# Will this change to a Trainium2 kernel pass its check?

The kernel runs 3 model parts in a row (beit, qwen317, starcoder3) on the 8 cores of one Trainium2 chip. It is written with Tile and Bass and kept as a source tree under src/, which a build step joins into one file. The check builds it, runs it in the instruction-level simulator with the race detector on, and compares the outputs with a reference. The source before the change passes.

## The change

~~~diff
--- a/src/beit/ln1.py
+++ b/src/beit/ln1.py
@@ -1,6 +1,6 @@
 from src.beit import fold, load
 from src.beit.config import FT, TILES
-from src.common import clock, stream
+from src.common import clock, consts, stream
 from src.common.counts import ROOT_LN1, STAT_LN1
 from src.common.kit import ACT, ADD, MUL, SUB
 SEMS = ("l_z", "l_st", "l_hn", "l_tr", "l_ev", "l_qk", "l_v", "l_qe", "l_ve")
@@ -45,6 +45,8 @@
         if i < TILES:
             nc.wait_ge(s["stat"], STAT_LN1 + i + 1)
             nc.activation(k.sb("b_rs")[:, i : i + 1], k.sb("b_mv")[:, i, 1:2], ACT.Sqrt, bias=k.sb("eps6")[:]).then_inc(s["root"], 1)
+        if i == 0:
+            consts.loads(k, nc, 1, 3)
         if i != 1 and i <= TILES:
             n = max(i - 1, 0)
             nc.wait_ge(s["l_tr"], n + 1)
--- a/src/beit/load.py
+++ b/src/beit/load.py
@@ -2,7 +2,7 @@
 from src.beit.config import ORDER, SLOT, TILES
 from src.common.consts import VECS, column
 from src.common.kit import ADD, MUL
-WQKV, BV, TOEP, WO, WUP, FILL, SMALL, WDOWN, END = 2, 8, 9, 10, 12, 13, 18, 25, 26
+WQKV, BV, TOEP, WO, WUP, SMALL, FILL, WDOWN, END = 2, 8, 9, 10, 12, 13, 20, 25, 26
 X = (0, 1, 5, 6, 7)
 SEMS = ("b_pre", "b_ga")
 MIXED = (("a_in", 80),)
@@ -16,18 +16,19 @@
     out.append((k.sb("b_toep")[:], bass.AP(bias[:, :].tensor, 0, [[1, 128], [1279, 2], [1, 1152]]), None))
     wo = rows(k, "beit_w_o")
     out += [(k.sb("b_wo")[:, j : j + 4, :], wo[:, j : j + 4, :], None) for j in (0, 4)]
-    out.append((k.sb("b_wup")[:], rows(k, "beit_w_up"), None))
-    assert len(out) == FILL
+    assert len(out) == WUP
     return out
 def loads(k, pid):
     x = k.ins["beit_x"]
-    out = [(k.sb(name)[:], k.ins[src][:].partition_broadcast(80), None) for name, src in (("b_bo", "beit_b_o"), ("b_lsa", "beit_ls_a"))]
+    out = [(k.sb("b_wup")[:], rows(k, "beit_w_up"), None)]
+    out += [(k.sb(name)[:], k.ins[src][:].partition_broadcast(80), None) for name, src in (("b_bo", "beit_b_o"), ("b_lsa", "beit_ls_a"))]
     for i in ORDER:
         a = SLOT[i]
         out.append((k.sb("b_xown")[a * 16 : (a + 1) * 16, :], x[bass.ds(pid * 16 + i * 128, 16), :], None))
-    out.append((k.sb("b_wdown")[:], rows(k, "beit_w_down"), MIXED))
-    assert len(out) == END - SMALL
+    assert len(out) == FILL - WUP
     return out
+def down_load(k):
+    return [(k.sb("b_wdown")[:], rows(k, "beit_w_down"), (("l_qe", 3 * TILES), ("l_ve", TILES)))]
 def by_eight(w):
     return w.rearrange("(p j) c -> p j c", j=8)
 def gains(k, engine):
--- a/src/beit/mlp.py
+++ b/src/beit/mlp.py
@@ -12,6 +12,7 @@
     if g == 0:
         clock.spin(k, 3, 10)
         stream.landed(k, nc, load.WUP)
+        nc.wait_ge(s["q_gain"], 2)
     nc.wait_ge(s[f"h_in{g}"], exchange.LANDED)
     for m in range(MT):
         if g:
--- a/src/beit/plan.py
+++ b/src/beit/plan.py
@@ -7,7 +7,7 @@
     folded, _ = stack(W1 + 35_328, ("b_wf", (128, 3, 8, 128), BF), ("b_bvb", (128, 128), F32), ("b_vrow", (1, 128), F32), ("b_one", (1, 128), F32),
                       ("b_kb", (128, 1), F32))
     weights2, _ = stack(ACTS + 40_960, ("b_p", (128, 3, 640), BF))
-    packs, _ = stack(ACTS + 55_296, ("vec_rows0", (128, 128), BF), ("vec_rows1", (128, 128), BF), ("vec_rows2", (128, 128), BF))
+    packs, _ = stack(ACTS + 55_296, ("vec_rows0", (128, 128), BF), ("vec_rows1", (128, 128), BF))
     first, _ = stack(ACTS, ("b_x", (128, 5, 1024), BF), ("b_hT", (128, 8, 640), BF))
     attn, end = stack(ACTS + 20_480, ("b_qT", (128, 2, 640), BF), ("b_kT", (128, 640), BF), ("b_v", (128, 5, 128), BF),
                       ("b_pT", (128, 2, 640), BF), ("b_mix", (128, 5, 128), BF), ("b_gb", (128, 2, 8), BF), ("b_g32", (128, 8), F32))
--- a/src/common/consts.py
+++ b/src/common/consts.py
@@ -7,7 +7,7 @@
 )
 WIDTH = tuple(sum(n for _, n in pack) for pack in PACKS)
 SEMS = ("c_pool", "c_d", "c_v0", "c_v1", "c_v2", "c_p")
-VECS = (7, 8, 9)
+VECS = (7, 8, 12)
 PLACE = ((3, 600), (2, 0), (2, 64))
 MASKED = -1e30
 def rows():
@@ -22,11 +22,12 @@
                 return k.sb(f"vecs{p}")[:, at + j : at + j + n]
             at += count
     raise KeyError(name)
-def loads(k, engine, p):
+def loads(k, engine, p, first=0, last=None):
     at = 0
-    for name, n in PACKS[p]:
+    for m, (name, n) in enumerate(PACKS[p]):
         src = k.ins[name][:].rearrange("(j f) -> j f", f=128)
-        engine.dma_start(out=k.sb(f"vec_rows{p}")[at : at + n, :], in_=src).then_inc(k.sem[f"c_v{p}"], 16)
+        if first <= m and (last is None or m < last):
+            engine.dma_start(out=k.sb(f"vec_rows{p}")[at : at + n, :], in_=src).then_inc(k.sem[f"c_v{p}"], 16)
         at += n
 def pool(k):
     nc, s = k.nc.gpsimd, k.sem["c_pool"]
@@ -44,7 +45,7 @@
 def turned(k, p):
     return k.bank_bf(PLACE[p][0])[:, PLACE[p][1] : PLACE[p][1] + WIDTH[p]]
 def vecs_dve(k, p):
-    k.nc.vector.wait_ge(k.sem["c_p"], 3 if p else 1)
+    k.nc.vector.wait_ge(k.sem["c_p"], p + 1)
     k.nc.vector.tensor_copy(k.sb(f"vecs{p}")[:], turned(k, p)).then_inc(k.sem["c_d"], 1)
 def dve_late(k):
     nc, s, ident = k.nc.vector, k.sem, k.sb("ident")
@@ -52,7 +53,7 @@
     nc.tensor_copy(k.sb("ident32")[:], ident[:]).then_inc(s["c_d"], 1)
     with k.nc.allow_low_precision("sums of zeros and one 1 are exact"):
         nc.tensor_reduce(k.sb("pick")[:], ident[:].rearrange("p (r q) -> p q r", q=16), axis=FREE, op=ADD).then_inc(s["c_d"], 1)
-    nc.wait_ge(s["c_d"], 11)
+    nc.wait_ge(s["c_d"], 10)
     nc.tensor_copy(k.sb("spread")[:, 112:128], k.sb("pick")[:]).then_inc(s["c_d"], 1)
 def pe(k, p):
     nc, s, n = k.nc.tensor, k.sem, WIDTH[p]
--- a/src/qwen/load.py
+++ b/src/qwen/load.py
@@ -1,25 +1,25 @@
-from src.beit.load import END as BEIT_END, FILL, MIXED, SMALL, rows
+from src.beit.load import END as BEIT_END, FILL, MIXED, WDOWN as BEIT_WDOWN, rows
 from src.common.kit import MUL
 WQ = FILL
 WKV = WQ + 1
-WO = BEIT_END + 2
-WDOWN = WO + 3
+WO = BEIT_END + 1
+WDOWN = WO + 4
 END = WDOWN + 6
-GATE_UP = (WKV + 2, WKV + 3, BEIT_END, BEIT_END + 1, WO + 1, WO + 2)
+GATE_UP = (WKV + 2, WKV + 3, BEIT_END, WO + 1, WO + 2, WO + 3)
 SEMS = ("q_small_in", "q_gain")
 def gate_up(k, c, n, credits):
     return k.sb("q_wgu")[:, c, :, n * 256 : (n + 1) * 256], rows(k, f"qwen317_w_{('gate', 'up')[n]}")[:, :, c * 256 : (c + 1) * 256], credits
 def first_loads(k):
     out = [(k.sb("q_wqkv")[:, :, lo : lo + n], rows(k, f"qwen317_w_{name}"), None) for name, lo, n in (("q", 0, 256), ("k", 256, 128), ("v", 384, 128))]
     out += [gate_up(k, 0, 0, None), gate_up(k, 0, 1, None)]
-    assert len(out) == SMALL - FILL
+    assert len(out) == BEIT_WDOWN - FILL
     return out
 def loads(k):
     normed, handed, joined = (("h_in1", 16),), (("y_in1", 16), ("ss_in1", 16)), (("h2_in0", 16),)
-    out = [gate_up(k, 1, 0, MIXED), gate_up(k, 1, 1, MIXED), (k.sb("q_wo")[:], rows(k, "qwen317_w_o"), normed),
+    out = [gate_up(k, 1, 0, MIXED), (k.sb("q_wo")[:], rows(k, "qwen317_w_o"), normed), gate_up(k, 1, 1, handed),
            gate_up(k, 2, 0, handed), gate_up(k, 2, 1, handed)]
     down = rows(k, "qwen317_w_down")
-    out += [(k.sb("q_wdown")[:, m, :], down[:, m, :], handed if m < 3 else joined) for m in range(6)]
+    out += [(k.sb("q_wdown")[:, m, :], down[:, m, :], handed if m < 2 else joined) for m in range(6)]
     assert len(out) == END - BEIT_END
     return out
 def small_sp(k):
@@ -30,10 +30,10 @@
         k.nc.sync.dma_start(out=k.sb("q_gnrow")[0:1, n * 128 : (n + 1) * 128], in_=k.ins[f"qwen317_g_{name}"][:].unsqueeze(0)).then_inc(s, 16)
 def gains_pe(k):
     k.nc.tensor.wait_ge(k.sem["q_small_in"], 64)
-    k.nc.tensor.matmul(k.bank(6)[:, 0:256], k.sb("ones")[0:1, :], k.sb("q_gnrow")[0:1, :], start=True, stop=True).then_inc(k.sem["q_gain"], 1)
+    k.nc.tensor.matmul(k.bank(2)[:, 256:512], k.sb("ones")[0:1, :], k.sb("q_gnrow")[0:1, :], start=True, stop=True).then_inc(k.sem["q_gain"], 1)
 def gains_dve(k):
     k.nc.vector.wait_ge(k.sem["q_gain"], 1)
-    k.nc.vector.tensor_copy(k.sb("q_gn")[:].rearrange("p n c -> p (n c)"), k.bank(6)[:, 0:256]).then_inc(k.sem["q_gain"], 1)
+    k.nc.vector.tensor_copy(k.sb("q_gn")[:].rearrange("p n c -> p (n c)"), k.bank(2)[:, 256:512]).then_inc(k.sem["q_gain"], 1)
 def tables_pool(k):
     nc, cs, gn, tab = k.nc.gpsimd, k.sb("q_cs"), k.sb("q_gn"), k.sb("q_tab")
     nc.wait_ge(k.sem["o_d"], 13)
--- a/src/qwen/plan.py
+++ b/src/qwen/plan.py
@@ -13,7 +13,7 @@
     attn2, _ = stack(W1, ("q_opart", (128, 2, 2048), BF))
     attn3, end = stack(ACTS + 45_568, ("b_hg", (128, 2, 256), BF), ("q_mixT", (128, 2, 2, 128), BF))
     attn4, end = stack(ACTS + 49_152, ("q_tab", (128, 2, 4, 3, 64), F32))
-    gains, _ = stack(ACTS + 56_064, ("q_gnrow", (1, 256), BF))
+    rows, _ = stack(W2 + 73_728, ("vec_rows2", (128, 128), BF), ("q_gnrow", (1, 256), BF))
     wide = [row for name in ("q_h_all", "q_h2_all") for row in stack(ACTS, (f"{name}0", (128, 8, 256), BF))[0] + stack(ACTS + 33_792, (f"{name}1", (128, 8, 256), BF))[0]]
     recv, _ = stack(ACTS + 4_096, ("q_recv_o", (128, 2, 2048), BF))
     recv2, _ = stack(W2, ("q_recv", (128, 2, 2048), BF))
@@ -24,5 +24,5 @@
                       *mlp.ROWS, ("r_sq", (128, 2, 256), F32), ("r_g", (128, 2, 384), F32), ("r_tok", (128, 2, 64), F32), ("r_rs", (128, 2, 16), F32),
                       ("s_mom", (128, 2, 48), F32), ("s_h", (128, 2, 384), BF))
     assert end <= ACTS + 58_880, end - ACTS
-    return weights + early + attn + attn2 + attn3 + attn4 + gains + recv + recv2 + wide + inputs + tok + part + acts
+    return weights + early + attn + attn2 + attn3 + attn4 + rows + recv + recv2 + wide + inputs + tok + part + acts
 
--- a/src/sections/first.py
+++ b/src/sections/first.py
@@ -18,9 +18,9 @@
     b_ln1.pe(k)
     b_attn.pe(k)
     consts.pe(k, 1)
+    b_oproj.pe(k)
     consts.pe(k, 2)
     q_load.gains_pe(k)
-    b_oproj.pe(k)
     b_mlp.up_pe(k, 0)
     b_mlp.down_pe(k, 0)
     b_mlp.down_pe(k, 1)
@@ -54,6 +54,7 @@
 def act(k):
     b_load.gains(k, k.nc.scalar)
     consts.loads(k, k.nc.scalar, 0)
+    consts.loads(k, k.nc.scalar, 1, 0, 3)
     b_ln1.act(k)
     b_attn.act(k)
     b_oproj.act(k)
@@ -88,11 +89,11 @@
     b_ln1.dve(k)
     b_attn.dve(k)
     consts.vecs_dve(k, 1)
-    consts.vecs_dve(k, 2)
     consts.dve_late(k)
     b_load.small_dve(k)
+    b_oproj.dve(k)
     q_load.gains_dve(k)
-    b_oproj.dve(k)
+    consts.vecs_dve(k, 2)
     b_mlp.down_dve(k, 0)
     b_mlp.down_dve(k, 1)
     for a in (0, 1):
@@ -125,8 +126,8 @@
 def pool(k):
     consts.pool(k)
     b_fold.scale_pool(k)
+    b_oproj.residual_pool(k)
     b_attn.pool(k)
-    b_oproj.residual_pool(k)
     b_oproj.pool(k)
     q_load.tables_pool(k)
     b_mlp.down_pool(k, 0)
@@ -145,10 +146,10 @@
     q_oproj.empty_pool(k, 1)
 def sp(k):
     stream.issue(k, b_load.first_loads(k), 0)
+    stream.issue(k, b_load.loads(k, k.nc.sync.partition_id()), b_load.WUP)
     stream.issue(k, q_load.first_loads(k), b_load.FILL)
-    consts.loads(k, k.nc.sync, 1)
+    stream.issue(k, b_load.down_load(k), b_load.WDOWN)
+    q_load.small_sp(k)
     consts.loads(k, k.nc.sync, 2)
-    q_load.small_sp(k)
-    stream.issue(k, b_load.loads(k, k.nc.sync.partition_id()), b_load.SMALL)
     stream.issue(k, q_load.loads(k), b_load.END, b_load.END)
 
~~~

## Review

The diff moves loads, packs and q_gnrow between queues and places. It edits src/sections/first.py on each engine. What is the order on PE and ACT in that file, around the moved calls?

~~~text
$ cat -n src/sections/first.py | sed -n '1,80p'
1	from src.beit import attn as b_attn
2	from src.beit import fold as b_fold
3	from src.beit import ln1 as b_ln1
4	from src.beit import load as b_load
5	from src.beit import mlp as b_mlp
6	from src.beit import oproj as b_oproj
7	from src.beit import tail as b_tail
8	from src.common import clock, consts, stream
9	from src.qwen import attn as q_attn
10	from src.qwen import load as q_load
11	from src.qwen import oproj as q_oproj
12	from src.qwen import qkv as q_qkv
13	def pe(k):
14	    k.nc.tensor.wait_ge(k.sem["c_pool"], 4)
15	    clock.spin(k, 3, 6)
16	    consts.pe(k, 0)
17	    clock.spin(k, 2, 3)
18	    b_ln1.pe(k)
19	    b_attn.pe(k)
20	    consts.pe(k, 1)
21	    consts.pe(k, 2)
22	    q_load.gains_pe(k)
23	    b_oproj.pe(k)
24	    b_mlp.up_pe(k, 0)
25	    b_mlp.down_pe(k, 0)
26	    b_mlp.down_pe(k, 1)
27	    b_mlp.up_pe(k, 1, lambda m: m % 2 and b_tail.reduce_pe(k, m // 2))
28	    b_tail.square_pe(k, 0)
29	    b_tail.square_pe(k, 1)
30	    b_mlp.down_pe(k, 2)
31	    q_qkv.pe(k, 0, 0, 16)
32	    q_qkv.pe(k, 1, 0, 8)
33	    q_attn.turn_pe(k, 0)
34	    q_qkv.pe(k, 1, 8, 12)
35	    q_attn.scores_pe(k, 0)
36	    q_qkv.pe(k, 1, 12, 16)
37	    b_mlp.down_pe(k, 3)
38	    q_attn.weights_pe(k, 0)
39	    q_attn.mix_pe(k, 0)
40	    q_oproj.pe(k, 0, 0, 2)
41	    q_attn.turn_pe(k, 1)
42	    q_oproj.pe(k, 0, 2, 4)
43	    q_attn.scores_pe(k, 1)
44	    b_mlp.down_pe(k, 4)
45	    q_attn.weights_pe(k, 1)
46	    q_attn.mix_pe(k, 1)
47	    q_oproj.sum_pe(k, 0)
48	    q_oproj.pe(k, 1, 0, 2)
49	    q_oproj.square_pe(k, 0)
50	    q_oproj.pe(k, 1, 2, 4)
51	    b_tail.late_pe(k)
52	    for a in range(5):
53	        b_tail.rows_pe(k, a)
54	def act(k):
55	    b_load.gains(k, k.nc.scalar)
56	    consts.loads(k, k.nc.scalar, 0)
57	    b_ln1.act(k)
58	    b_attn.act(k)
59	    b_oproj.act(k)
60	    b_mlp.up_act(k, 0)
61	    b_mlp.down_act(k, 0)
62	    b_mlp.down_act(k, 1)
63	    b_mlp.up_act(k, 1, 0, 2)
64	    b_tail.square_act(k, 0)
65	    b_mlp.up_act(k, 1, 2, 4)
66	    b_tail.square_act(k, 1)
67	    b_tail.square_out(k, 0)
68	    b_tail.square_out(k, 1)
69	    k.warm("Sqrt", 5)
70	    b_mlp.down_act(k, 2)
71	    q_qkv.root_act(k, 0)
72	    q_qkv.root_act(k, 1)
73	    q_qkv.empty_act(k, 0)
74	    q_attn.soft_act(k, 0)
75	    b_mlp.down_act(k, 3)
76	    q_qkv.empty_act(k, 1)
77	    q_oproj.empty_act(k, 0)
78	    q_attn.soft_act(k, 1)
79	    b_mlp.down_act(k, 4)
80	    k.warm("Sqrt", 2)
~~~

PE order was consts.pe 1, consts.pe 2, gains_pe, then b_oproj.pe at lines 20-23; the change puts oproj between the packs. The diff also changes the c_d wait from 11 to 10 and the c_p wait to p + 1. Who increments c_p, c_d and c_v, and which banks do the pack transposes take in consts.py?

~~~text
$ cat -n src/common/consts.py | sed -n '1,75p'
1	from concourse import mybir
2	from src.common.kit import ADD, BF, F32, FREE
3	PACKS = (
4	    (("beit_b_q", 1), ("beit_b_k", 1)),
5	    (("beit_g_m", 8), ("beit_b_m", 8), ("beit_b_up", 4), ("beit_b_down", 8), ("beit_ls_m", 8)),
6	    (("qwen317_g_a", 16), ("qwen317_g_m", 16), ("starcoder3_g_m", 24), ("starcoder3_b_m", 24), ("starcoder3_b_up", 6)),
7	)
8	WIDTH = tuple(sum(n for _, n in pack) for pack in PACKS)
9	SEMS = ("c_pool", "c_d", "c_v0", "c_v1", "c_v2", "c_p")
10	VECS = (7, 8, 9)
11	PLACE = ((3, 600), (2, 0), (2, 64))
12	MASKED = -1e30
13	def rows():
14	    return [("ident", (128, 128), BF), ("flip", (128, 128), BF), ("pick", (128, 16), BF), ("spread", (128, 240), BF), ("ident32", (128, 128), F32), ("ones", (128, 128), BF),
15	            *((f"vecs{p}", (128, w), F32) for p, w in enumerate(WIDTH)),
16	            ("mask", (128, 128), BF), ("warm", (128, 8), F32), ("ones32", (128, 1), F32), ("twos32", (128, 1), F32), ("eps6", (128, 1), F32), ("eps5", (128, 1), F32)]
17	def column(k, name, j, n=1):
18	    for p, pack in enumerate(PACKS):
19	        at = 0
20	        for other, count in pack:
21	            if other == name:
22	                return k.sb(f"vecs{p}")[:, at + j : at + j + n]
23	            at += count
24	    raise KeyError(name)
25	def loads(k, engine, p):
26	    at = 0
27	    for name, n in PACKS[p]:
28	        src = k.ins[name][:].rearrange("(j f) -> j f", f=128)
29	        engine.dma_start(out=k.sb(f"vec_rows{p}")[at : at + n, :], in_=src).then_inc(k.sem[f"c_v{p}"], 16)
30	        at += n
31	def pool(k):
32	    nc, s = k.nc.gpsimd, k.sem["c_pool"]
33	    for name in ("ident", "flip", "mask"):
34	        nc.memset(k.sb(name)[:], 0.0).then_inc(s, 1)
35	    differ, least = mybir.AluOpType.not_equal, mybir.AluOpType.is_ge
36	    for n, (name, step, base, op, fill) in enumerate((("ident", -1, 0, differ, 1.0), ("flip", 1, -127, differ, 1.0), ("mask", -1, 0, least, MASKED))):
37	        t = k.sb(name)[:]
38	        nc.wait_ge(s, n + 1)
39	        nc.affine_select(out=t, in_=t, pattern=[[step, 128]], compare_op=op, fill=fill, base=base, channel_multiplier=1).then_inc(s, 1)
40	def dve(k):
41	    nc, s = k.nc.vector, k.sem
42	    for name, value in (("eps6", 1e-6), ("eps5", 1e-5), ("ones", 1.0), ("ones32", 1.0), ("twos32", 2.0), ("spread", 0.0)):
43	        nc.memset(k.sb(name)[:], value).then_inc(s["c_d"], 1)
44	def turned(k, p):
45	    return k.bank_bf(PLACE[p][0])[:, PLACE[p][1] : PLACE[p][1] + WIDTH[p]]
46	def vecs_dve(k, p):
47	    k.nc.vector.wait_ge(k.sem["c_p"], 3 if p else 1)
48	    k.nc.vector.tensor_copy(k.sb(f"vecs{p}")[:], turned(k, p)).then_inc(k.sem["c_d"], 1)
49	def dve_late(k):
50	    nc, s, ident = k.nc.vector, k.sem, k.sb("ident")
51	    nc.wait_ge(s["c_pool"], 4)
52	    nc.tensor_copy(k.sb("ident32")[:], ident[:]).then_inc(s["c_d"], 1)
53	    with k.nc.allow_low_precision("sums of zeros and one 1 are exact"):
54	        nc.tensor_reduce(k.sb("pick")[:], ident[:].rearrange("p (r q) -> p q r", q=16), axis=FREE, op=ADD).then_inc(s["c_d"], 1)
55	    nc.wait_ge(s["c_d"], 11)
56	    nc.tensor_copy(k.sb("spread")[:, 112:128], k.sb("pick")[:]).then_inc(s["c_d"], 1)
57	def pe(k, p):
58	    nc, s, n = k.nc.tensor, k.sem, WIDTH[p]
59	    nc.wait_ge(s["c_pool"], 4)
60	    nc.wait_ge(s[f"c_v{p}"], 16 * len(PACKS[p]))
61	    nc.transpose(turned(k, p), k.sb(f"vec_rows{p}")[0:n, :], k.sb("ident")[0:n, 0:n]).then_inc(s["c_p"], 1)
~~~

In consts.py, c_d runs six memsets, vecs0 (7), then after the change vecs1 (8), ident32 (9), pick (10), spread (11), vecs2 (12), if no other increments exist. Which lines of src/ wait on or increment c_d, c_p, c_v, use VECS, q_gain, q_small_in, or the l_qe and l_ve counts?

~~~text
$ grep -rnE 'c_d"|c_p"|c_v|VECS|q_gain|q_small_in|"l_qe"|"l_ve"|column\(|landed\(' src
src/qwen/mlp.py:13:        stream.landed(k, nc, load.GATE_UP[2 * c])
src/qwen/mlp.py:14:        stream.landed(k, nc, load.GATE_UP[2 * c + 1])
src/qwen/load.py:9:SEMS = ("q_small_in", "q_gain")
src/qwen/load.py:26:    s = k.sem["q_small_in"]
src/qwen/load.py:32:    k.nc.tensor.wait_ge(k.sem["q_small_in"], 64)
src/qwen/load.py:33:    k.nc.tensor.matmul(k.bank(6)[:, 0:256], k.sb("ones")[0:1, :], k.sb("q_gnrow")[0:1, :], start=True, stop=True).then_inc(k.sem["q_gain"], 1)
src/qwen/load.py:35:    k.nc.vector.wait_ge(k.sem["q_gain"], 1)
src/qwen/load.py:36:    k.nc.vector.tensor_copy(k.sb("q_gn")[:].rearrange("p n c -> p (n c)"), k.bank(6)[:, 0:256]).then_inc(k.sem["q_gain"], 1)
src/qwen/load.py:40:    nc.wait_ge(k.sem["q_gain"], 2)
src/qwen/qkv.py:20:                stream.landed(k, nc, n)
src/qwen/oproj.py:12:        stream.landed(k, nc, load.WO)
src/qwen/oproj.py:56:    gain = rows.each_token(column(k, "qwen317_g_m", 0, FT), FT)
src/common/stream.py:14:def landed(k, engine, n):
src/common/mlp.py:48:                stream.landed(k, nc, M.down_load + m)
src/common/consts.py:9:SEMS = ("c_pool", "c_d", "c_v0", "c_v1", "c_v2", "c_p")
src/common/consts.py:10:VECS = (7, 8, 9)
src/common/consts.py:17:def column(k, name, j, n=1):
src/common/consts.py:29:        engine.dma_start(out=k.sb(f"vec_rows{p}")[at : at + n, :], in_=src).then_inc(k.sem[f"c_v{p}"], 16)
src/common/consts.py:43:        nc.memset(k.sb(name)[:], value).then_inc(s["c_d"], 1)
src/common/consts.py:47:    k.nc.vector.wait_ge(k.sem["c_p"], 3 if p else 1)
src/common/consts.py:48:    k.nc.vector.tensor_copy(k.sb(f"vecs{p}")[:], turned(k, p)).then_inc(k.sem["c_d"], 1)
src/common/consts.py:52:    nc.tensor_copy(k.sb("ident32")[:], ident[:]).then_inc(s["c_d"], 1)
src/common/consts.py:54:        nc.tensor_reduce(k.sb("pick")[:], ident[:].rearrange("p (r q) -> p q r", q=16), axis=FREE, op=ADD).then_inc(s["c_d"], 1)
src/common/consts.py:55:    nc.wait_ge(s["c_d"], 11)
src/common/consts.py:56:    nc.tensor_copy(k.sb("spread")[:, 112:128], k.sb("pick")[:]).then_inc(s["c_d"], 1)
src/common/consts.py:60:    nc.wait_ge(s[f"c_v{p}"], 16 * len(PACKS[p]))
src/common/consts.py:61:    nc.transpose(turned(k, p), k.sb(f"vec_rows{p}")[0:n, :], k.sb("ident")[0:n, 0:n]).then_inc(s["c_p"], 1)
src/beit/tail.py:53:        op = nc.tensor_tensor(rows.tiles(out[:, n, :]), rows.tiles(k.sb("b_y0T")[:, a, :]), rows.each_token(column(k, "qwen317_g_a", 8 * n, 8), 8), MUL)
src/beit/mlp.py:14:        stream.landed(k, nc, load.WUP)
src/beit/mlp.py:28:        nc.activation(k.sb(f"b_hidT{g}")[:, m, :], k.bank(m)[:, 0 : (hi - lo) * 128], ACT.Gelu_apprx_tanh, bias=column(k, "beit_b_up", m)).then_inc(s["u_g"], 1)
src/beit/mlp.py:34:        stream.landed(k, nc, load.WDOWN)
src/beit/attn.py:14:    nc.wait_ge(s["l_qe"], 3 * TILES)
src/beit/attn.py:15:    nc.wait_ge(s["l_ve"], TILES)
src/beit/attn.py:16:    stream.landed(k, nc, load.TOEP)
src/beit/fold.py:4:from src.common.consts import VECS, column
src/beit/fold.py:10:        stream.landed(k, engine, load.WQKV + m)
src/beit/fold.py:48:    nc.wait_ge(s["c_d"], VECS[0])
src/beit/fold.py:49:    nc.tensor_scalar(k.sb("b_q8")[:], k.bank(3)[:, 0:1], column(k, "beit_b_q", 0), 0.125, ADD, MUL).then_inc(s["w_d"], 1)
src/beit/fold.py:50:    nc.tensor_scalar(k.sb("b_kb")[:], k.bank(3)[:, 1:2], column(k, "beit_b_k", 0), 0.0, ADD, ADD).then_inc(s["w_d"], 1)
src/beit/fold.py:55:    stream.landed(k, nc, load.BV)
(60 lines in all)
~~~

The diff also moves gains into bank 2, columns 256 to 512, and leaves the transposes of packs 1 and 2 in bank 2. Which lines of src/beit name a bank, so that a user of bank 2 between oproj and the MLP can be found?

~~~text
$ grep -rnE 'bank(_bf)?\(' src/beit
src/beit/tail.py:11:    rows.add_up(k, k.bank(4 + a), k.sb("b_recv")[:, a, :], FT).then_inc(s["t_p"], 1)
src/beit/tail.py:17:        mm = rows.add_up(k, k.bank(0)[:, (a - EARLY) * 128 : (a - EARLY + 1) * 128], k.sb("b_recv")[:, a, :], FT)
src/beit/tail.py:23:    nc.tensor_tensor(k.sb("b_ylate")[:], k.bank(0)[:, 0 : n * 128].rearrange("p (a j q) -> p a j q", a=n, q=16), scale, MUL).then_inc(s["t_d"], 1)
src/beit/tail.py:31:    nc.tensor_tensor(tmp, k.bank(4 + a)[:, 0:128].rearrange("p (j q) -> p j q", q=16), scale, MUL).then_inc(s["t_d"], 1)
src/beit/tail.py:42:        mm = nc.matmul(k.bank(4 + a)[0:16, 0:1], k.sb("b_ysq")[:, a, j * 16 : (j + 1) * 16], k.sb("ones")[:, 0:1], start=j == 0, stop=j == FT - 1)
src/beit/tail.py:47:    nc.activation(k.sb("q_ss")[:, a : a + 1], k.bank(4 + a)[0:16, 0:1], ACT.Copy).then_inc(s["t_a"], 1)
src/beit/tail.py:67:    nc.transpose(k.bank_bf(1 + a % 2)[:, 0:128], k.sb("b_y0T")[:, a, :], k.sb("ident")[:]).then_inc(s["t_p"], 1)
src/beit/tail.py:71:    nc.activation(k.sb("b_y0")[:, a, :], k.bank_bf(1 + a % 2)[:, 0:128], ACT.Copy).then_inc(s["t_a"], 1)
src/beit/mlp.py:21:            mm = nc.matmul(k.bank(m)[:, 0 : (hi - lo) * 128], k.sb("b_wup")[:, j, m * 128 : (m + 1) * 128], rhs, start=j == 0, stop=j == FT - 1)
src/beit/mlp.py:28:        nc.activation(k.sb(f"b_hidT{g}")[:, m, :], k.bank(m)[:, 0 : (hi - lo) * 128], ACT.Gelu_apprx_tanh, bias=column(k, "beit_b_up", m)).then_inc(s["u_g"], 1)
src/beit/mlp.py:44:            mm = nc.matmul(k.bank(PAIR[a] + n), k.sb(f"b_hidT{g}")[:, m, t * 128 : (t + 1) * 128], k.sb("b_wdown")[:, m, n * 512 : (n + 1) * 512], start=m == 0, stop=m == MT - 1)
src/beit/mlp.py:51:    nc.tensor_copy(k.sb("b_part")[:, a, 0:512], k.bank(PAIR[a])).then_inc(s["d_ed"], 1)
src/beit/mlp.py:57:    nc.activation(k.sb("b_part")[:, a, 512:1024], k.bank(PAIR[a] + 1), ACT.Copy).then_inc(s["d_ea"], 1)
src/beit/attn.py:24:            tr = nc.transpose(k.bank_bf(6)[:, c * 128 : (c + 1) * 128], p[:, u % DEPTH, c * 128 : (c + 1) * 128], k.sb("ident")[:])
src/beit/attn.py:33:            mm = nc.matmul(k.bank(7)[:, 0:64], pT[:, u % 2, c * 128 : (c + 1) * 128], v[:, c, head : head + 64], start=c == 0, stop=c == TILES - 1)
src/beit/attn.py:43:    return k.bank(2 * (u % DEPTH), 2)
src/beit/attn.py:58:                nc.tensor_copy(k.sb("b_pT")[:, u % 2, :], k.bank_bf(6)[:, 0:640]).then_inc(s["a_pd"], 1)
src/beit/attn.py:72:            nc.activation(k.sb("b_pT")[:, 1, :], k.bank_bf(6)[:, 0:640], ACT.Copy).then_inc(s["a_pa"], 1)
src/beit/attn.py:77:            nc.activation(k.sb("b_mix")[:, n // 2, n % 2 * 64 : n % 2 * 64 + 64], k.bank(7)[:, 0:64], ACT.Copy,
src/beit/fold.py:30:            mm = nc.matmul(k.bank(3)[:, n : n + 1], w[:, n, j, :], b[:, j : j + 1], start=j == 0, stop=j == FT - 1)
src/beit/fold.py:33:        mm = nc.matmul(k.bank(3)[0:1, 128:256], b[:, j : j + 1], w[:, 2, j, :], start=j == 0, stop=j == FT - 1)
src/beit/fold.py:38:    nc.matmul(k.bank(2)[:, 0:128], k.sb("b_one")[0:1, :], k.sb("b_vrow")[0:1, :], start=True, stop=True).then_inc(s["w_b"], 1)
src/beit/fold.py:49:    nc.tensor_scalar(k.sb("b_q8")[:], k.bank(3)[:, 0:1], column(k, "beit_b_q", 0), 0.125, ADD, MUL).then_inc(s["w_d"], 1)
src/beit/fold.py:50:    nc.tensor_scalar(k.sb("b_kb")[:], k.bank(3)[:, 1:2], column(k, "beit_b_k", 0), 0.0, ADD, ADD).then_inc(s["w_d"], 1)
src/beit/fold.py:51:    nc.tensor_copy(k.sb("b_vrow")[0:1, :], k.bank(3)[0:1, 128:256]).then_inc(s["w_d"], 1)
src/beit/fold.py:56:    nc.tensor_tensor(k.sb("b_bvb")[:], k.bank(2)[:, 0:128], k.sb("b_bv")[:], ADD).then_inc(s["w_d"], 1)
src/beit/ln1.py:31:            nc.tensor_tensor(k.sb("b_v")[:, n, :], k.bank(6 + n % 2)[:, 0:128], k.sb("b_bvb")[:], ADD).then_inc(s["l_ve"], 1)
src/beit/ln1.py:51:            nc.activation(hT[:, :, n * 128 : (n + 1) * 128], k.bank_bf(n % 2).rearrange("p (j t) -> p j t", j=FT), ACT.Copy).then_inc(s["l_ev"], 1)
src/beit/ln1.py:56:            ps, at = k.bank(4 + n % 2), slice(n * 128, (n + 1) * 128)
src/beit/ln1.py:72:                t = nc.transpose(k.bank_bf(i % 2)[:, j * 128 : (j + 1) * 128], h[:, i, j::FT], k.sb("ident")[:])
src/beit/ln1.py:93:                    out = k.bank(6 + n % 2)[:, 0:128] if m == 2 else k.bank(4 + n % 2)[:, m * 128 : (m + 1) * 128]
src/beit/oproj.py:16:    turn(nc, (k.bank_bf(0), k.bank_bf(1)), mixo, ident, s["o_p"])
src/beit/oproj.py:25:    turn(nc, (k.bank_bf(4), k.bank_bf(5)), h2, ident, s["o_p"], ((s["o_d"], 15), (s["o_a"], 2)))
src/beit/oproj.py:28:        t = nc.transpose(k.bank(6 + j // HALF)[:, j % HALF * OWN : (j % HALF + 1) * OWN], k.sb("b_x1")[:, j * 128 : (j + 1) * 128], k.sb("ident32")[0:OWN, 0:OWN])
src/beit/oproj.py:32:    return k.bank(n)[0:OWN, 0:QUARTER]
src/beit/oproj.py:52:    nc.tensor_copy(k.sb("b_mixT")[:, 0:HALF, :], k.bank_bf(0)[:, 0 : HALF * OWN].rearrange("p (j t) -> p j t", t=OWN)).then_inc(s["o_d"], 1)
src/beit/oproj.py:70:    turned = k.bank_bf(4, 2).rearrange("p (h x) -> p h x", h=2)[:, :, 0 : HALF * OWN].rearrange("p h (j t) -> p h j t", t=OWN)
src/beit/oproj.py:80:        src = k.bank(6 + h)[:, 0 : HALF * OWN].rearrange("p (j a q) -> p a j q", j=HALF, q=16)
src/beit/oproj.py:88:    nc.activation(k.sb("b_mixT")[:, HALF:FT, :], k.bank_bf(1)[:, 0 : HALF * OWN].rearrange("p (j t) -> p j t", t=OWN), ACT.Copy).then_inc(s["o_a"], 1)
~~~

The greps show the first c_d and q_gain users in a cut list, and src/beit/mlp.py line 21 writes bank(m). Hazard: gains_dve raises q_gain to 2 before vecs_dve(2) reads bank 2. Others: c_d counts, vec_rows2 placement, credits, queues. What does up_pe wait for ahead of m = 2?

~~~text
$ cat -n src/beit/mlp.py | sed -n '1,60p'
1	from src.beit import load
2	from src.beit.config import EARLY, FT, GROUPS, MT, TILES
3	from src.beit.oproj import RESIDUAL
4	from src.common import clock, exchange, stream
5	from src.common.consts import column
6	from src.common.kit import ACT
7	SEMS = ("u_m", "u_g", "d_o", "d_ed", "d_ea", "d_sent")
8	REMOTE = ("d_in0", "d_in1", "d_in2")
9	PAIR = (4, 6, 6, 6, 6)
10	def up_pe(k, g, after=lambda m: None):
11	    nc, s, (lo, hi) = k.nc.tensor, k.sem, GROUPS[g]
12	    if g == 0:
13	        clock.spin(k, 3, 10)
14	        stream.landed(k, nc, load.WUP)
15	    nc.wait_ge(s[f"h_in{g}"], exchange.LANDED)
16	    for m in range(MT):
17	        if g:
18	            nc.wait_ge(s["u_g"], m + 1)
19	        for j in range(FT):
20	            rhs = k.sb(f"b_h2T_all{g}")[:, :, j, :].rearrange("p r (a q) -> p a r q", q=16)
21	            mm = nc.matmul(k.bank(m)[:, 0 : (hi - lo) * 128], k.sb("b_wup")[:, j, m * 128 : (m + 1) * 128], rhs, start=j == 0, stop=j == FT - 1)
22	        mm.then_inc(s["u_m"], 1)
23	        after(m)
24	def up_act(k, g, m0=0, m1=MT):
25	    nc, s, (lo, hi) = k.nc.scalar, k.sem, GROUPS[g]
26	    for m in range(m0, m1):
27	        nc.wait_ge(s["u_m"], MT * g + m + 1)
28	        nc.activation(k.sb(f"b_hidT{g}")[:, m, :], k.bank(m)[:, 0 : (hi - lo) * 128], ACT.Gelu_apprx_tanh, bias=column(k, "beit_b_up", m)).then_inc(s["u_g"], 1)
29	def down_pe(k, a):
30	    nc, s = k.nc.tensor, k.sem
31	    g = int(a >= EARLY)
32	    t = a - GROUPS[g][0]
33	    if a == 0:
34	        stream.landed(k, nc, load.WDOWN)
35	        nc.wait_ge(s["o_d"], RESIDUAL + 2 * TILES)
36	    for n, (beit, qwen) in enumerate((("d_ed", "x_ed"), ("d_ea", "x_ea"))):
37	        if a >= EARLY:
38	            nc.wait_ge(s[beit], a)
39	        if a == TILES - 1:
40	            nc.wait_ge(s[qwen], 2)
41	        for m in range(MT):
42	            if n == 0 and t == 0:
43	                nc.wait_ge(s["u_g"], MT * g + m + 1)
44	            mm = nc.matmul(k.bank(PAIR[a] + n), k.sb(f"b_hidT{g}")[:, m, t * 128 : (t + 1) * 128], k.sb("b_wdown")[:, m, n * 512 : (n + 1) * 512], start=m == 0, stop=m == MT - 1)
45	        mm.then_inc(s["d_o"], 1)
46	def down_dve(k, a):
47	    nc, s = k.nc.vector, k.sem
48	    if a == 0:
49	        nc.wait_ge(s["a_sent"], exchange.SENT * TILES)
50	    nc.wait_ge(s["d_o"], 2 * a + 1)
51	    nc.tensor_copy(k.sb("b_part")[:, a, 0:512], k.bank(PAIR[a])).then_inc(s["d_ed"], 1)
52	def down_act(k, a):
53	    nc, s = k.nc.scalar, k.sem
54	    if a == 0:
55	        nc.wait_ge(s["a_sent"], exchange.SENT * TILES)
56	    nc.wait_ge(s["d_o"], 2 * a + 2)
57	    nc.activation(k.sb("b_part")[:, a, 512:1024], k.bank(PAIR[a] + 1), ACT.Copy).then_inc(s["d_ea"], 1)
58	def down_pool(k, a):
59	    k.nc.gpsimd.wait_ge(k.sem["d_ed"], a + 1)
60	    k.nc.gpsimd.wait_ge(k.sem["d_ea"], a + 1)
~~~

Line 15 waits on h_in0 and lines 16-21 have no u_g wait for g = 0. The added q_gain wait precedes vecs_dve(2). Does oproj's DVE or PE code order anything with that copy or wait on c_d?

~~~text
$ cat -n src/beit/oproj.py | sed -n '1,80p'
1	from src.beit import load
2	from src.beit.config import FT, GROUPS, OWN, TILES
3	from src.common import clock, exchange, stream
4	from src.common.consts import column
5	from src.common.counts import ROOT_LN2, STAT_LN2
6	from src.common.kit import ACT, ADD, MUL, SUB
7	SEMS = ("o_p", "o_d", "o_a", "o_xb", "h_sent")
8	RESIDUAL = 19
9	QUARTERS, QUARTER = 4, 256
10	REMOTE = ("h_in0", "h_in1")
11	HALF = FT // 2
12	def pe(k):
13	    nc, s, ident, mixo, h2 = k.nc.tensor, k.sem, k.sb("ident"), k.sb("b_mixo"), k.sb("b_h2")
14	    clock.spin(k, 5, 10)
15	    nc.wait_ge(s["a_in"], exchange.LANDED * TILES)
16	    turn(nc, (k.bank_bf(0), k.bank_bf(1)), mixo, ident, s["o_p"])
17	    nc.wait_ge(s["o_d"], 1)
18	    nc.wait_ge(s["o_a"], 1)
19	    for n in range(QUARTERS):
20	        for j in range(FT):
21	            if n == 0 and j % HALF == 0:
22	                stream.landed(k, nc, load.WO + j // HALF)
23	            mm = nc.matmul(quarter(k, n), k.sb("b_mixT")[:, j, :], k.sb("b_wo")[:, j, n * QUARTER : (n + 1) * QUARTER], start=j == 0, stop=j == FT - 1)
24	        mm.then_inc(s["o_p"], 1)
25	    turn(nc, (k.bank_bf(4), k.bank_bf(5)), h2, ident, s["o_p"], ((s["o_d"], 15), (s["o_a"], 2)))
26	    nc.wait_ge(s["o_d"], 12)
27	    for j in range(FT):
28	        t = nc.transpose(k.bank(6 + j // HALF)[:, j % HALF * OWN : (j % HALF + 1) * OWN], k.sb("b_x1")[:, j * 128 : (j + 1) * 128], k.sb("ident32")[0:OWN, 0:OWN])
29	        if j % HALF == HALF - 1:
30	            t.then_inc(s["o_p"], 1)
31	def quarter(k, n):
32	    return k.bank(n)[0:OWN, 0:QUARTER]
33	def residual_pool(k):
34	    nc, s, xb = k.nc.gpsimd, k.sem["o_xb"], k.sb("b_xb")
35	    nc.wait_ge(k.sem["l_ve"], TILES)
36	    for n in range(7):
37	        stream.landed(k, nc, load.SMALL + n)
38	    nc.tensor_tensor(xb[:], k.sb("b_bo")[:], k.sb("b_lsa")[:], MUL).then_inc(s, 1)
39	    nc.wait_ge(s, 1)
40	    nc.tensor_tensor(xb[:], xb[:], k.sb("b_xown")[:], ADD).then_inc(s, 1)
41	def turn(nc, banks, src, ident, done, ready=None):
42	    for j in range(FT):
43	        if ready and j % HALF == 0:
44	            nc.wait_ge(*ready[j // HALF])
45	        t = nc.transpose(banks[j // HALF][:, j % HALF * OWN : (j % HALF + 1) * OWN], src[:, j * 128 : (j + 1) * 128], ident[0:OWN, 0:OWN])
46	        if j % HALF == HALF - 1:
47	            t.then_inc(done, 1)
48	def dve(k):
49	    nc, s, x1, xb = k.nc.vector, k.sem, k.sb("b_x1"), k.sb("b_xb")
50	    bn, mv, rs = k.sb("b_bn")[0:OWN], k.sb("b_mv")[0:OWN], k.sb("b_rs")[0:OWN]
51	    nc.wait_ge(s["o_p"], 1)
52	    nc.tensor_copy(k.sb("b_mixT")[:, 0:HALF, :], k.bank_bf(0)[:, 0 : HALF * OWN].rearrange("p (j t) -> p j t", t=OWN)).then_inc(s["o_d"], 1)
53	    nc.wait_ge(s["o_xb"], 2)
54	    for n in range(QUARTERS):
55	        at = slice(n * QUARTER, (n + 1) * QUARTER)
56	        nc.wait_ge(s["o_p"], 3 + n)
57	        nc.tensor_tensor(x1[:, at], quarter(k, n), k.sb("b_lsa")[:, at], MUL).then_inc(s["o_d"], 1)
58	        nc.wait_ge(s["o_d"], 3 * n + 2)
59	        nc.tensor_tensor(x1[:, at], x1[:, at], xb[:, at], ADD).then_inc(s["o_d"], 1)
60	        nc.wait_ge(s["o_d"], 3 * n + 3)
61	        nc.bn_stats(out=bn[:, n // 2, n % 2, :], in_=x1[:, at]).then_inc(s["o_d"], 1)
62	    nc.wait_ge(s["o_d"], 13)
63	    nc.bn_aggr(out=mv[:, 0, :], in_=bn[:, 0:2, :, :].rearrange("p a b c -> p (a b) c")).then_inc(s["stat"], 1)
64	    nc.wait_ge(s["root"], ROOT_LN2 + 1)
65	    nc.reciprocal(rs[:, 0:1], rs[:, 0:1]).then_inc(s["flip"], 1)
66	    nc.wait_ge(s["flip"], ROOT_LN2 + 1)
67	    nc.scalar_tensor_tensor(rs[:, 1:2], mv[:, 0, 0:1], -1.0, rs[:, 0:1], MUL, MUL).then_inc(s["o_d"], 1)
68	    nc.tensor_scalar(k.sb("b_h2")[:, 0:512], x1[:, 0:512], mv[:, 0, 0:1], rs[:, 0:1], SUB, MUL).then_inc(s["o_d"], 1)
69	    nc.wait_ge(s["o_p"], 8)
70	    turned = k.bank_bf(4, 2).rearrange("p (h x) -> p h x", h=2)[:, :, 0 : HALF * OWN].rearrange("p h (j t) -> p h j t", t=OWN)
71	    for g, (lo, hi) in enumerate(GROUPS):
72	        n = 16 * (hi - lo)
73	        tmp, out = (k.sb(f"b_h2{name}{g}")[:].rearrange("p (h j) t -> p h j t", h=2) for name in ("s", "T"))
74	        gain, bias = (column(k, f"beit_{name}_m", 0, FT).rearrange("p (h j) -> p h j", h=2).unsqueeze(3).to_broadcast([128, 2, HALF, n]) for name in ("g", "b"))
75	        nc.tensor_tensor(tmp, turned[:, :, :, 16 * lo : 16 * hi], gain, MUL).then_inc(s["o_d"], 1)
76	        nc.wait_ge(s["o_d"], 16 + 2 * g)
77	        nc.tensor_tensor(out, tmp, bias, ADD).then_inc(s["o_d"], 1)
78	    for h in range(2):
79	        nc.wait_ge(s["o_p"], 9 + h)
80	        src = k.bank(6 + h)[:, 0 : HALF * OWN].rearrange("p (j a q) -> p a j q", j=HALF, q=16)
~~~

In oproj.py, o_d at line 17 orders pack 1's copy, and line 26 (o_d 12) orders the quarter readers before the pack 2 transpose. Lines 12-80 show no wait on pack 2's copy. Does small_dve or gains in beit/load.py wait on a c_d value that vecs_dve(2) now raises later?

~~~text
$ cat -n src/beit/load.py | sed -n '1,70p'
1	import concourse.bass as bass
2	from src.beit.config import ORDER, SLOT, TILES
3	from src.common.consts import VECS, column
4	from src.common.kit import ADD, MUL
5	WQKV, BV, TOEP, WO, WUP, FILL, SMALL, WDOWN, END = 2, 8, 9, 10, 12, 13, 18, 25, 26
6	X = (0, 1, 5, 6, 7)
7	SEMS = ("b_pre", "b_ga")
8	MIXED = (("a_in", 80),)
9	def first_loads(k):
10	    x, wq = k.ins["beit_x"], k.sb("b_wqkv")
11	    tiles = [(k.sb("b_x")[:, i, :], x[i * 128 : (i + 1) * 128, :], None) for i in range(TILES)]
12	    weights = [(wq[:, n, :, :], by_eight(k.ins[f"beit_w_{name}"][:, :]), None) for n, name in enumerate(("q", "k", "v"))]
13	    out = tiles[:2] + weights + tiles[2:]
14	    out.append((k.sb("b_bv")[:], k.ins["beit_b_v"][:].partition_broadcast(128), None))
15	    bias = k.ins["beit_pos_bias"]
16	    out.append((k.sb("b_toep")[:], bass.AP(bias[:, :].tensor, 0, [[1, 128], [1279, 2], [1, 1152]]), None))
17	    wo = rows(k, "beit_w_o")
18	    out += [(k.sb("b_wo")[:, j : j + 4, :], wo[:, j : j + 4, :], None) for j in (0, 4)]
19	    out.append((k.sb("b_wup")[:], rows(k, "beit_w_up"), None))
20	    assert len(out) == FILL
21	    return out
22	def loads(k, pid):
23	    x = k.ins["beit_x"]
24	    out = [(k.sb(name)[:], k.ins[src][:].partition_broadcast(80), None) for name, src in (("b_bo", "beit_b_o"), ("b_lsa", "beit_ls_a"))]
25	    for i in ORDER:
26	        a = SLOT[i]
27	        out.append((k.sb("b_xown")[a * 16 : (a + 1) * 16, :], x[bass.ds(pid * 16 + i * 128, 16), :], None))
28	    out.append((k.sb("b_wdown")[:], rows(k, "beit_w_down"), MIXED))
29	    assert len(out) == END - SMALL
30	    return out
31	def by_eight(w):
32	    return w.rearrange("(p j) c -> p j c", j=8)
33	def gains(k, engine):
34	    for n, name in enumerate(("beit_g_a", "beit_b_a")):
35	        engine.dma_start(out=k.sb("b_gb")[:, n, :], in_=k.ins[name][:].rearrange("(p j) -> p j", j=8)).then_inc(k.sem["b_ga"], 16)
36	def rows(k, name):
37	    return k.ins[name][:, :].rearrange("(j p) c -> p j c", p=128)
38	def small_dve(k):
39	    nc, s = k.nc.vector, k.sem["b_pre"]
40	    nc.wait_ge(k.sem["c_d"], VECS[1])
41	    nc.tensor_copy(k.sb("b_lsmT")[:], column(k, "beit_ls_m", 0, 8)).then_inc(s, 1)
42	    nc.tensor_tensor(k.sb("b_bdl")[:], column(k, "beit_b_down", 0, 8), column(k, "beit_ls_m", 0, 8), MUL).then_inc(s, 1)
~~~

Line 40 waits VECS[1], 8, which vecs1 reaches ahead of it, so pack 2 is not needed there. What are all the c_d and c_p waits left over the whole of src/, which widths does GROUPS give for bank 2, and where are W1, W2 and ACTS set?

~~~text
$ grep -rnE 'c_d|"c_p"|"c_v|VECS\[|GROUPS =|^ACTS|^W1|^W2|ACTS =|W2 =|W2 \+|W2,|^EARLY|EARLY =' src
src/qwen/plan.py:6:    weights, end = stack(W2, ("q_wqkv", (128, 16, 512), BF), ("q_wo", (128, 2, 2048), BF), ("q_wgu", (128, 3, 16, 512), BF), ("q_wdown", (128, 6, 2048), BF))
src/qwen/plan.py:19:    recv2, _ = stack(W2, ("q_recv", (128, 2, 2048), BF))
src/common/consts.py:9:SEMS = ("c_pool", "c_d", "c_v0", "c_v1", "c_v2", "c_p")
src/common/consts.py:29:        engine.dma_start(out=k.sb(f"vec_rows{p}")[at : at + n, :], in_=src).then_inc(k.sem[f"c_v{p}"], 16)
src/common/consts.py:43:        nc.memset(k.sb(name)[:], value).then_inc(s["c_d"], 1)
src/common/consts.py:47:    k.nc.vector.wait_ge(k.sem["c_p"], 3 if p else 1)
src/common/consts.py:48:    k.nc.vector.tensor_copy(k.sb(f"vecs{p}")[:], turned(k, p)).then_inc(k.sem["c_d"], 1)
src/common/consts.py:52:    nc.tensor_copy(k.sb("ident32")[:], ident[:]).then_inc(s["c_d"], 1)
src/common/consts.py:54:        nc.tensor_reduce(k.sb("pick")[:], ident[:].rearrange("p (r q) -> p q r", q=16), axis=FREE, op=ADD).then_inc(s["c_d"], 1)
src/common/consts.py:55:    nc.wait_ge(s["c_d"], 11)
src/common/consts.py:56:    nc.tensor_copy(k.sb("spread")[:, 112:128], k.sb("pick")[:]).then_inc(s["c_d"], 1)
src/common/consts.py:60:    nc.wait_ge(s[f"c_v{p}"], 16 * len(PACKS[p]))
src/common/consts.py:61:    nc.transpose(turned(k, p), k.sb(f"vec_rows{p}")[0:n, :], k.sb("ident")[0:n, 0:n]).then_inc(s["c_p"], 1)
src/common/layout.py:2:W1 = 3_328
src/common/layout.py:3:W2 = W1 + 43_520
src/common/layout.py:4:ACTS = W2 + 98_304
src/beit/config.py:6:EARLY = 2
src/beit/config.py:7:GROUPS = ((0, EARLY), (EARLY, TILES))
src/beit/fold.py:48:    nc.wait_ge(s["c_d"], VECS[0])
src/beit/load.py:40:    nc.wait_ge(k.sem["c_d"], VECS[1])
src/star/plan.py:8:    recv, end = stack(W2 + 8_192, ("s_recv", (128, 2, 3072), BF), ("s_y2", (128, 2, 384), BF), ("s_t", (128, 2, 256), F32))
src/star/plan.py:9:    assert end <= W2 + 24_576
src/star/plan.py:10:    down, _ = stack(W2 + 24_576, ("s_wdown", (128, 6, 3072), BF))
src/star/plan.py:11:    outs, end = stack(W2 + 73_728, ("y2_sb0", (128, 8, 384), BF), ("y2_sb1", (128, 8, 384), BF))
src/star/plan.py:13:    part, end = stack(W2 + 61_440, ("s_part", (128, 2, 3072), BF))
src/star/plan.py:14:    assert end == W2 + 73_728
~~~

No line of src/ waits c_d above VECS[1] but the spread wait, so nothing waits for pack 2's copy by that count; GROUPS[0] is (0, 2), 256 columns. W2 is W1 + 43520. The b_wdown credits changed to l_qe and l_ve. Who shares b_wdown's bytes in beit/plan.py?

~~~text
$ cat -n src/beit/plan.py | sed -n '1,45p'
1	from src.common.arena import stack
2	from src.common.kit import BF, F32
3	from src.common.layout import ACTS, TAIL, W1
4	def plan():
5	    weights, _ = stack(W1, ("b_toep", (128, 2, 1152), BF), ("b_wqkv", (128, 3, 8, 128), BF), ("b_wo", (128, 8, 1024), BF),
6	                       ("b_wup", (128, 8, 512), BF), ("b_wdown", (128, 4, 1024), BF))
7	    folded, _ = stack(W1 + 35_328, ("b_wf", (128, 3, 8, 128), BF), ("b_bvb", (128, 128), F32), ("b_vrow", (1, 128), F32), ("b_one", (1, 128), F32),
8	                      ("b_kb", (128, 1), F32))
9	    weights2, _ = stack(ACTS + 40_960, ("b_p", (128, 3, 640), BF))
10	    packs, _ = stack(ACTS + 55_296, ("vec_rows0", (128, 128), BF), ("vec_rows1", (128, 128), BF), ("vec_rows2", (128, 128), BF))
11	    first, _ = stack(ACTS, ("b_x", (128, 5, 1024), BF), ("b_hT", (128, 8, 640), BF))
12	    attn, end = stack(ACTS + 20_480, ("b_qT", (128, 2, 640), BF), ("b_kT", (128, 640), BF), ("b_v", (128, 5, 128), BF),
13	                      ("b_pT", (128, 2, 640), BF), ("b_mix", (128, 5, 128), BF), ("b_gb", (128, 2, 8), BF), ("b_g32", (128, 8), F32))
14	    assert end <= ACTS + 30_720
15	    ring, _ = stack(ACTS + 30_720, ("b_h", (128, 5, 1024), BF))
16	    mlp, end = stack(ACTS, ("b_h2T_all0", (128, 8, 8, 32), BF), ("b_h2T_all1", (128, 8, 8, 48), BF), ("b_recv", (128, 5, 1024), BF), ("b_part", (128, 5, 1024), BF),
17	                     ("b_hidT1", (128, 4, 384), BF), ("b_hidT0", (128, 4, 256), BF), ("b_h2", (80, 1024), BF), ("b_h2T0", (128, 8, 32), BF), ("b_h2T1", (128, 8, 48), BF),
18	                     ("b_ylate", (128, 3, 8, 16), F32))
19	    assert end <= ACTS + 40_960
20	    scaled = stack(ACTS + 55_296, ("b_h2s0", (128, 8, 32), F32))[0] + stack(ACTS + 56_832, ("b_h2s1", (128, 8, 48), F32))[0]
21	    keep, end = stack(ACTS + 40_960, ("b_x1", (80, 1024), F32), ("b_xb", (80, 1024), F32), ("b_bo", (80, 1024), BF),
22	                      ("b_lsa", (80, 1024), BF), ("b_mixo", (80, 1024), BF), ("b_mixT", (128, 8, 80), BF), ("b_bv", (128, 128), BF),
23	                      ("b_xown", (80, 1024), BF), ("b_bn", (128, 5, 2, 6), F32), ("b_mv", (128, 5, 2), F32), ("b_rs", (128, 5), F32),
24	                      ("b_nmax", (128, 10), F32), ("b_sum", (128, 10), F32), ("b_rec", (128, 10), F32), ("b_q8", (128, 1), F32),
25	                      ("b_bdl", (128, 8), F32), ("b_lsmT", (128, 8), F32), ("b_xbT", (128, 5, 8, 16), F32), ("b_y0T", (128, 5, 128), BF),
26	                      ("b_ytmp", (128, 2, 8, 16), F32), ("b_ysq", (128, 2, 128), BF), ("b_y0", (128, 5, 128), BF))
27	    assert end <= TAIL, end - ACTS
28	    return weights + weights2 + packs + folded + first + attn + ring + mlp + scaled + keep
~~~

The loads are also renumbered in one SP queue and share the semaphores of src/common/stream.py. How does issue place waits for credits and slots, and how does landed count them?

~~~text
$ cat -n src/common/stream.py | sed -n '1,40p'
1	from src.common.sems import RING
2	RUN = 512
3	def names():
4	    return [f"ring{n}" for n in range(RING)]
5	def issue(k, loads, first, first_short=1 << 30):
6	    sp = k.nc.sync
7	    for n, (out, src, credit) in enumerate(loads, first):
8	        if n >= RING:
9	            sp.wait_ge(k.sem[f"ring{n % RING}"], 16 * (n // RING))
10	        long = n >= first_short and len(src.shape) == 2 and src.shape[1] > RUN
11	        for name, count in credit or ():
12	            sp.wait_ge(k.sem[name], count)
13	        sp.dma_start(out=out, in_=src, max_dma_last_dim=RUN if long else None).then_inc(k.sem[f"ring{n % RING}"], 16)
14	def landed(k, engine, n):
15	    engine.wait_ge(k.sem[f"ring{n % RING}"], 16 * (n // RING + 1))
~~~

b_wdown starts at W1 + 35328, over b_wf, b_bvb, b_vrow, b_one and b_kb; issue waits for a load's ring predecessor and its credits before the SP start. Neither file orders bank 2. up_pe calls clock.spin(k, 3, 10) at line 13 of mlp.py. Does spin hold any semaphore wait, or write a bank?

~~~text
$ cat -n src/common/clock.py | sed -n '1,40p'
1	def spin(k, bank, count):
2	    ident = k.sb("ident")[:]
3	    for _ in range(count):
4	        k.nc.tensor.matmul(k.bank(bank), ident, ident.unsqueeze(1).to_broadcast([128, 4, 128]), start=True, stop=True)
~~~

Spin holds no wait; in up_pe it writes bank 3, so it orders nothing on bank 2. One link remains: the sends that raise h_in0, and the end of oproj.dve. Do lines 80 on of oproj.py wait for anything DVE does after oproj.dve, such as vecs_dve(2)?

~~~text
$ cat -n src/beit/oproj.py | sed -n '78,125p'
78	    for h in range(2):
79	        nc.wait_ge(s["o_p"], 9 + h)
80	        src = k.bank(6 + h)[:, 0 : HALF * OWN].rearrange("p (j a q) -> p a j q", j=HALF, q=16)
81	        out = k.sb("b_xbT")[:, :, h * HALF : (h + 1) * HALF, :]
82	        for a in range(TILES):
83	            bias = k.sb("b_bdl")[:, h * HALF : (h + 1) * HALF].unsqueeze(2).to_broadcast([128, HALF, 16])
84	            nc.tensor_tensor(out[:, a, :, :], src[:, a, :, :], bias, ADD).then_inc(s["o_d"], 1)
85	def act(k):
86	    nc, s = k.nc.scalar, k.sem
87	    nc.wait_ge(s["o_p"], 2)
88	    nc.activation(k.sb("b_mixT")[:, HALF:FT, :], k.bank_bf(1)[:, 0 : HALF * OWN].rearrange("p (j t) -> p j t", t=OWN), ACT.Copy).then_inc(s["o_a"], 1)
89	    nc.wait_ge(s["stat"], STAT_LN2 + 1)
90	    nc.activation(k.sb("b_rs")[0:OWN, 0:1], k.sb("b_mv")[0:OWN, 0, 1:2], ACT.Sqrt, bias=k.sb("eps6")[0:OWN]).then_inc(s["root"], 1)
91	    nc.wait_ge(s["o_d"], 14)
92	    nc.activation(k.sb("b_h2")[:, 512:1024], k.sb("b_x1")[:, 512:1024], ACT.Identity, bias=k.sb("b_rs")[0:OWN, 1:2], scale=k.sb("b_rs")[0:OWN, 0:1]).then_inc(s["o_a"], 1)
93	def pool(k):
94	    for g in range(2):
95	        k.nc.gpsimd.wait_ge(k.sem["o_d"], 17 + 2 * g)
96	        exchange.spread(k, k.sb(f"b_h2T_all{g}")[:], k.sb(f"b_h2T{g}")[:], "R p j t -> S p R j t", f"h_in{g}", "h_sent")
~~~

Pool sends wait o_d 17 and 19 (oproj.py lines 94-96), so nothing there waits for vecs_dve(2). The forecast rests on bank 2: the reader of pack 2's transpose against the matmul of up_pe at m = 2. Does the check report that pair?

## Verdict

1. The change moves pack 2's transpose and gains_pe behind b_oproj.pe. DVE now runs b_oproj.dve, gains_dve, vecs_dve(2).
2. Before, vecs_dve(2) stood ahead of b_oproj.dve, so PE's wait on o_d 1 (oproj.py:17) ordered its read of bank 2.
3. Now up_pe waits for WUP, q_gain 2 and h_in0. q_gain 2 is raised by gains_dve, one call before vecs_dve(2). The h_in0 sends wait for o_d 17, also raised earlier. Mlp.py:16-21 has no u_g wait for g = 0, and clock.spin holds none.
4. PLACE puts pack 2 at bank 2, BF columns 64 to 150 (16+16+24+24+6 = 86), bytes 128 to 300. The m = 2 matmul writes 2 * 128 F32 columns of bank 2, bytes 0 to 1024. They overlap; gains at columns 256 to 512 do not. Nothing orders the vecs2 read with this write: it fires as a data race.
5. Closed: c_d reaches 8, 9, 10, 11, 12 in the new order, and the waits are VECS[0], VECS[1] and 10. The oproj quarter readers of bank 2 precede the transpose by o_d 12 (line 26). b_wdown at W1 + 35328 waits for l_qe and l_ve; load counts meet 12, 20, 25, 26.
6. Open, weighed lower: the W2 + 73728 rows against q_wdown, whose first two loads carry the y_in1 and ss_in1 credits and whose other four carry h2_in0, and the new credits of gate_up and q_wdown.

Forecast: data race.

## The check

~~~text
tile_stack_beit_qwen317_starcoder3.py: 37 modules, 1760 lines
E   concourse.bass_interp.WorkerRaceCondition: Worker process crashed during simulation: 1 (exit code 1), 2 (exit code 1), 3 (exit code 1), 4 (exit code 1), 5 (exit code 1), 6 (exit code 1), 7 (exit code 1)
E   Worker 1 raised bass_rust.PsumBankConflict: PSUM bank conflict (core 0): PE WRITE(psum_all) and the earlier DVE READ(psum_all) both use PSUM bank 2, partitions 0-31, and nothing orders them: the earlier instruction is DVE instruction #112 and engine PE is only synchronized with DVE instructions through #111. Two engines may not access one 2048-byte PSUM bank within the same 32-partition quadrant at the same time, reads included and whether or not their bytes overlap (here partitions 0-127 on DVE and 0-127 on PE): the bank is one single-ported RAM per partition and the hardware does not arbitrate. On trn2 the NEFF runs to completion and NRT reports TRAINIUM_NC_ERROR_TYPE_PSUM_COLLISION (NRT_EXEC_COMPLETED_WITH_ERR, code 1004), a colliding read can return corrupted data and a colliding Activation or DVE write is mostly dropped; measured for every pairing of a PE write, an Activation read or write and a DVE read or write in one block, clean across quadrants and across banks. Order the two with a semaphore wait, or put them on different banks. (neuron-cc's scheduler fences such pairs
E   Prior Instruction I-2441 : DVE TensorCopy wait:S[c_p]>=3 out=[dt.float32@timed_kernel/vecs2_103_set:[[86, 128], [1, 86]]] in=[dt.bfloat16@psum_all_set+2112:[[8192, 128], [1, 86]]]  update:S[c_d]++1 layer=timed_kernel
E   Current Instruction I-1174 :  PE Matmult out=[dt.float32@psum_all_set+1024:[[4096, 128], [1, 256]]] in=[dt.bfloat16@timed_kernel/b_h2T_all0_133_set:[[2048, 128], [16, 2], [256, 8], [1, 16]], dt.bfloat16@timed_kernel/b_wup_113_set+256:[[4096, 128], [1, 128]]] start_tensor_calc=True stop_tensor_calc=False tile_size=(128, 128) tile_position=(0, 0)  layer=timed_kernel
E   Prior READ AP: PhysicalAccessPattern(ap=[[8192, 128], [1, 86]], offset=2112, dtype=dt.bfloat16, dynamic_ap_info=None, memref='psum_all', memsetref='psum_all_set', shape_register=None, bass_ap=None)
E   Current WRITE AP: PhysicalAccessPattern(ap=[[4096, 128], [1, 256]], offset=1024, dtype=dt.float32, dynamic_ap_info=None, memref='psum_all', memsetref='psum_all_set', shape_register=None, bass_ap=None)
E   Prior Instruction Traceback:
E     File "test_sim_stack_beit_qwen317_starcoder3.py", line 1161, in test_tile_stack_beit_qwen317_starcoder3
E       _rtest()
E     File "test_sim_stack_beit_qwen317_starcoder3.py", line 867, in test_tile_stack_beit_qwen317_starcoder3
E       _ret = tile_stack_beit_qwen317_starcoder3_kernel(tc, ins, outs)
E     File "src/main.py:60, in tile_stack_beit_qwen317_starcoder3_kernel
E       sections_first__dve(k)
E     File "src/sections/first.py:96, in sections_first__dve
E       common_consts__vecs_dve(k, 2)
E     File "src/common/consts.py:49, in common_consts__vecs_dve
E       k.nc.vector.tensor_copy(k.sb(f"vecs{p}")[:], common_consts__turned(k, p)).then_inc(k.sem["c_d"], 1)
E   Current Instruction Traceback:
E     File "test_sim_stack_beit_qwen317_starcoder3.py", line 1161, in test_tile_stack_beit_qwen317_starcoder3
E       _rtest()
E     File "test_sim_stack_beit_qwen317_starcoder3.py", line 867, in test_tile_stack_beit_qwen317_starcoder3
E       _ret = tile_stack_beit_qwen317_starcoder3_kernel(tc, ins, outs)
E     File "src/main.py:56, in tile_stack_beit_qwen317_starcoder3_kernel
E       sections_first__pe(k)
E     File "src/sections/first.py:24, in sections_first__pe
E       beit_mlp__up_pe(k, 0)
E     File "src/beit/mlp.py:22, in beit_mlp__up_pe
E       mm = nc.matmul(k.bank(m)[:, 0 : (hi - lo) * 128], k.sb("b_wup")[:, j, m * 128 : (m + 1) * 128], rhs, start=j == 0, stop=j == beit_config__FT - 1)
E   (The other workers' errors are in this exception's `raised`, and on stderr.)
1 failed
~~~

## Finding the cause

The check reported the forecast pair: DVE #112, vecs_dve(2), against PE's matmul of up_pe, both on PSUM bank 2, with PE synchronized only through DVE #111. Does a wait on c_d VECS[2] in up_pe, in place of q_gain 2, order the two and let the kernel pass?

The message names a PSUM bank conflict on bank 2: the DVE tensor_copy of vecs_dve(2) reads the 86 BF columns of pack 2 at element 2112, and the PE matmul of up_pe(k, 0) writes from F32 element 1024, bank 2. The change put vecs_dve(2) after b_oproj.dve and gains_dve, and gave up_pe only q_gain 2 as guard. gains_dve raises q_gain to 2, and the pack 2 copy is the DVE instruction after it, so PE is synchronized through #111, not #112. Swapping the two DVE calls would not do: vecs_dve(2) waits for c_p 3 and gains_pe could then write bank 2 during its read. The copy raises c_d to 12, VECS[2]; DVE issues it after the gains copy, so that one wait covers both readers.

~~~diff
--- a/src/beit/mlp.py
+++ b/src/beit/mlp.py
@@ -2,7 +2,7 @@
 from src.beit.config import EARLY, FT, GROUPS, MT, TILES
 from src.beit.oproj import RESIDUAL
 from src.common import clock, exchange, stream
-from src.common.consts import column
+from src.common.consts import VECS, column
 from src.common.kit import ACT
 SEMS = ("u_m", "u_g", "d_o", "d_ed", "d_ea", "d_sent")
 REMOTE = ("d_in0", "d_in1", "d_in2")
@@ -12,7 +12,7 @@
     if g == 0:
         clock.spin(k, 3, 10)
         stream.landed(k, nc, load.WUP)
-        nc.wait_ge(s["q_gain"], 2)
+        nc.wait_ge(s["c_d"], VECS[2])
     nc.wait_ge(s[f"h_in{g}"], exchange.LANDED)
     for m in range(MT):
         if g:
~~~

The bank 2 conflict should go away, since c_d 12 comes only with the last of the two DVE reads. No cycle arises: that copy needs c_p 3 and q_gain 1, both raised by PE ahead of up_pe. The kernel likely passes; the W2 + 73728 rows and the new load credits remain the unread risk.

~~~text
tile_stack_beit_qwen317_starcoder3.py: 37 modules, 1760 lines
Relative error of output 0 in the simulator: 3.366e-03
Relative error of output 1 in the simulator: 4.791e-03
Relative error of output 2 in the simulator: 5.373e-03
1 passed
~~~

The fix was run again with one part left out at a time (lines of the changed kernel):
- src/beit/mlp.py:5: needed; without it: E   NameError: name 'VECS' is not defined
- src/beit/mlp.py:15: needed; without it: E   concourse.bass_interp.WorkerRaceCondition: Worker process crashed during simulation: 2 (exit code 1), 3 (exit code 1), 4 (exit code 1), 5 (exit code 1), 6 (exit code 1), 7 (exit code 1), 8 (exit c

## Why

In the changed src/sections/first.py, DVE runs b_oproj.dve, gains_dve and then vecs_dve(2), whose tensor_copy reads pack 2 from PSUM bank 2. In src/beit/mlp.py, up_pe(k, 0) writes that bank at m = 2; its waits on q_gain 2 and h_in0 rest on DVE instructions ahead of the copy. The check stopped with a PSUM bank conflict: PE was synchronized with DVE through #111, and the read was #112. With a wait on c_d VECS[2], raised to 12 by the copy itself, in place of q_gain 2, the kernel passed.

Between the pack 2 copy and the first PE write to bank 2 after it, a wait on a count raised by that copy or a later DVE instruction held (c_d 12; o_d 1 before the change), and waits resting on earlier DVE instructions failed.

Read before the verdict: src/sections/first.py:1-80, src/common/consts.py:1-75, src/beit/mlp.py:1-60, src/beit/oproj.py:1-80, src/beit/load.py:1-70, src/beit/plan.py:1-45, src/common/stream.py:1-40, src/common/clock.py:1-40, src/beit/oproj.py:78-125.
